# Will this change to a Trainium2 kernel pass its check?

The kernel runs 3 model parts in a row (ditxl, bertb, codegen350) on the 8 cores of one Trainium2 chip. It is written with Tile and Bass and kept as a source tree under src/, which a build step joins into one file. The check builds it, runs it in the instruction-level simulator with the race detector on, and compares the outputs with a reference. The source before the change passes.

## The change

~~~diff
--- a/src/bertb/attn.py
+++ b/src/bertb/attn.py
@@ -34,7 +34,7 @@
     return c.a.bank(3 + half)[0:MY_T, 0 : 6 * (E + 1)].rearrange("p (h e) -> p h e", h=6)
 def mix_pe(c, half):
     if half == 0:
-        c.pe.wait_ge(c.s.bv_in, 48)
+        c.pe.wait_ge(c.s.bv_in, 16)
     c.pe.wait_ge(c.s.bt_ev, 3 * half + 3)
     for s in range(3):
         for i in range(6):
--- a/src/bertb/layer.py
+++ b/src/bertb/layer.py
@@ -2,10 +2,12 @@
 from src.bertb import attn, loads, mlp, proj, qkv
 from src.codegen350 import loads as codegen, prep
 from src.ditxl import mlp as ditxl
-SENDS = 16
+SENDS = 18
 PE = "S0 S1 S2 S3 T0 S4 T1 S5 T2 X0 T3 T4 T5 X1"
 DVE = "S0 S1 S2 T0 S3 T1 S4 T2 S5 T3 X0 T4 T5 X1"
 def run(c):
+    loads.vectors(c)
+    qkv.values_sp(c)
     loads.late(c)
     codegen.run(c)
     qkv.pool(c)
@@ -23,7 +25,6 @@
     prep.keys_pe(c, range(0, 6))
     mlp.columns_pe(c)
     prep.keys_pe(c, range(6, 12))
-    qkv.values(c)
     for m in range(6):
         attn.exp_act(c, m)
     mlp.up_act(c)
--- a/src/bertb/loads.py
+++ b/src/bertb/loads.py
@@ -10,16 +10,16 @@
 def early(c):
     w = {n: c.x[f"bertb_w_{n}"][:, :].rearrange("(k p) c -> p k c", p=128) for n in ("q", "k", "v", "o", "up")}
     c.sp.wait_ge(c.s.q_pe, 10)
+    c.sp.wait_ge(c.s.m_pe, 3)
+    c.sp.wait_ge(c.s.rx_h2c, PER_SEND)
     for i, n in enumerate("qkv"):
         issue(c, AT[n], c.a["bw_qkv"][:, i, :, :], w[n])
     issue(c, AT["o"], c.a["bw_o"][:], w["o"])
-    c.sp.wait_ge(c.s.m_pe, 3)
-    c.sp.wait_ge(c.s.rx_h2, PER_SEND)
     issue(c, AT["up"], c.a["bw_up"][:], w["up"])
-def late(c):
+def vectors(c):
     for n in VECTORS:
         issue(c, AT[n], c.a[n][:], c.x[f"bertb_{KEYS[n]}"][:].partition_broadcast(MY_T))
+def late(c):
     c.sp.wait_ge(c.s.rx_k, PER_SEND)
-    c.sp.wait_ge(c.s.rx_v, PER_SEND)
     issue(c, AT["down"], c.a["bw_down"][:], c.x["bertb_w_down"][:, :].rearrange("(k p) c -> p k c", p=128))
 
--- a/src/bertb/plan.py
+++ b/src/bertb/plan.py
@@ -13,7 +13,7 @@
     ]],
     "act": [[
         ("dy_stays", (128, 1152), BF),
-        ("bxT", (128, KT * MY_T), BF), ("bqT", (128, KT, 64), BF), ("bkT", (128, KT * MY_T), BF), ("bv", (MY_T, D), BF),
+        ("bxT", (128, KT * MY_T), BF), ("bqT", (128, KT, 64), BF), ("bkT", (128, KT * MY_T), BF), ("bv", (MY_T, HEADS, E + 1), BF),
         ("bnmax", (128, 6), F32), ("brinv", (MY_T, HEADS), F32), ("bmixT", (128, KT * MY_T), BF),
         ("bx1", (MY_T, D), F32), ("bt", (MY_T, D), F32), ("bxn", (MY_T, D), BF), ("bx1T", (128, KT * MY_T), BF), ("bhidT", (128, HM * MY_T), BF),
         ("bst", (MY_T, 24), F32), ("bmv", (MY_T, 2), F32), ("brstd", (MY_T, 1), F32),
--- a/src/bertb/qkv.py
+++ b/src/bertb/qkv.py
@@ -3,7 +3,7 @@
 from src.common.arena import BF
 from src.common.blocks import by_tiles, transposes
 from src.common.stream import landed
-from src.bertb.config import CHUNK, COL_K, COL_Q, D, HEADS, KT, MY_T, SCALE
+from src.bertb.config import CHUNK, COL_K, COL_Q, D, E, HEADS, KT, MY_T, SCALE
 from src.bertb.loads import AT
 ALU = mybir.AluOpType
 def columns(c, first, n):
@@ -11,7 +11,7 @@
 def tiles(ap):
     return ap.rearrange("p (m t) -> p m t", t=MY_T)
 def v_all(c):
-    return c.a.dram("bv_dram", (8 * MY_T, D), BF)
+    return c.a.dram("bv_dram", (8 * MY_T, HEADS * (E + 1)), BF)
 def pe(c):
     a, s, pe = c.a, c.s, c.pe
     pe.wait_ge(s.f_dve, 2)
@@ -42,26 +42,26 @@
     for n in (0, 1):
         v.wait_ge(s.bq_pe, 3 + n)
         at = slice(CHUNK * n, CHUNK * n + CHUNK)
-        v.tensor_tensor(a["bv"][:, at], a.bank(3 + n)[0:MY_T, 0:CHUNK], a["bbv"][:, at], ALU.add).then_inc(s.bq_dve, 1)
+        ps, bias = (t.rearrange("p (h e) -> p h e", e=E) for t in (a.bank(3 + n)[0:MY_T, 0:CHUNK], a["bbv"][:, at]))
+        v.tensor_tensor(a["bv"][:, 6 * n : 6 * n + 6, 0:E], ps, bias, ALU.add).then_inc(s.bq_dve, 1)
     v.wait_ge(s.bq_pe, 5)
     v.wait_ge(s.b_pool, 1)
     v.scalar_tensor_tensor(a["bqT"][:, :, 0:MY_T], tiles(a.bank(2)[:, 0 : KT * MY_T]), SCALE, columns(c, COL_Q, KT), op0=ALU.mult, op1=ALU.add).then_inc(s.bq_dve, 1)
 def pool(c):
     a, s, g = c.a, c.s, c.pool
     g.memset(a["bqT"][:], 0.0)
-    g.memset(a["bv_all"][:, :, :, 64:65], 1.0).then_inc(s.b_pool, 1)
+    g.memset(a["bv"][:, :, E : E + 1], 1.0).then_inc(s.b_pool, 1)
     g.wait_ge(s.bq_dve, 2)
     exchange.gather(c, a["bkT_all"][:], a["bkT"][:], s.rx_k)
     g.wait_ge(s.bq_dve, 4)
-    exchange.send(c, v_all(c)[:, :], a["bv"][:], s.rx_v, repeat="R p f -> S (R p) f")
+    exchange.send(c, v_all(c)[:, :], a["bv"][:].rearrange("p h e -> p (h e)"), s.rx_v, repeat="R p f -> S (R p) f")
+    g.wait_ge(s.rx_k, exchange.PER_SEND)
+    g.wait_ge(s.rx_v, exchange.PER_SEND)
 def residual(c):
     a, g, s = c.a, c.pool, c.s
     g.wait_ge(*landed(c, AT["bbo"]))
     g.tensor_tensor(a["bx1"][:], a["dy"][0:MY_T, 0:D], a["bbo"][:], ALU.add).then_inc(s.b_pool, 1)
-def values(c):
-    c.act.wait_ge(c.s.rx_v, exchange.PER_SEND)
-    c.act.wait_ge(c.s.b_pool, 1)
-    for s in range(3):
-        src = v_all(c)[128 * s : 128 * s + 128, :].rearrange("p (h e) -> p h e", h=HEADS)
-        c.act.dma_start(out=c.a["bv_all"][:, s, :, 0:64], in_=src).then_inc(c.s.bv_in, 16)
+def values_sp(c):
+    c.sp.wait_ge(c.s.rx_v, exchange.PER_SEND)
+    c.sp.dma_start(out=c.a["bv_all"][:], in_=v_all(c)[:, :].rearrange("(s p) (h e) -> p s h e", p=128, h=HEADS)).then_inc(c.s.bv_in, 16)
 
--- a/src/codegen350/layer.py
+++ b/src/codegen350/layer.py
@@ -1,5 +1,5 @@
 from src.codegen350 import attn, mlp, prep, qkv
-SENDS = 18
+SENDS = 20
 def run(c):
     qkv.pool(c)
     mlp.pool(c)
--- a/src/ditxl/layer.py
+++ b/src/ditxl/layer.py
@@ -2,7 +2,7 @@
 from src.common.order import steps
 from src.bertb import loads as bertb
 from src.ditxl import attn, gates, ln1, loads, mlp, mod, proj, qkv
-SENDS = 11
+SENDS = 13
 ATTN_PE = "Q0 Q1 S0 S1 Q2 T0 S2 Q3 T1 S3 V0 V1 T2 S4 V2 V3 T3 S5 V4 V5 T4 S6 T5 S7 M X0 T6 S8 T7 S9 T8 S10 T9 S11 T10 T11 X1"
 ATTN_ACT = "Q0 E0 Q2 E1 E2 V0 V1 E3 V2 V3 E4 V4 V5 E5 E6 E7 E8 E9 E10 E11"
 ATTN_DVE = "Q1 S0 S1 T0 S2 Q3 T1 S3 T2 S4 T3 S5 T4 S6 T5 S7 M X0 T6 S8 T7 S9 T8 S10 N T9 S11 T10 T11 X1"
@@ -27,9 +27,9 @@
     gates.pool(c)
     attn.mix_send(c, 1)
     proj.pool_residual(c)
+    mlp.pad(c)
     proj.pool_rstd(c)
     proj.send(c)
-    mlp.pad(c)
     mlp.residual(c)
     mlp.down_send(c)
     c.pool.wait_ge(c.s.tx, SENDS * c.pool.remote_dma_broadcast_local_sem_inc)
--- a/src/ditxl/mlp.py
+++ b/src/ditxl/mlp.py
@@ -9,21 +9,30 @@
     return slice(CHUNK * n, CHUNK * n + CHUNK)
 def up_pe(c):
     h2 = c.a["dh2_all"][:].rearrange("p r (k t) -> p r k t", k=KT)
+    def product(n, k):
+        m, half = divmod(n, 2)
+        w = c.a["dw_up"][:, k, 128 * m : 128 * m + HT[m]]
+        return c.pe.matmul(c.a.bank(n % 8)[0 : HT[m], 0:CHUNK], w, h2[:, 4 * half : 4 * half + 4, k, :], start=k == 0, stop=k == KT - 1)
     c.pe.wait_ge(*landed(c, AT["w_up"]))
-    c.pe.wait_ge(c.s.rx_h2, exchange.PER_SEND)
+    c.pe.wait_ge(c.s.p_dve, 7)
+    c.pe.wait_ge(c.s.p_act, 2)
+    for piece, rx in enumerate((c.s.rx_h2a, c.s.rx_h2b, c.s.rx_h2c)):
+        c.pe.wait_ge(rx, exchange.PER_SEND)
+        if piece < 2:
+            for k in range(3 * piece, 3 * piece + 3):
+                for n in range(8):
+                    product(n, k)
     for n in range(10):
-        m, half = divmod(n, 2)
-        if n >= 4:
-            c.pe.wait_ge(c.s.u_act, n - 3)
-        for k in range(KT):
-            w = c.a["dw_up"][:, k, 128 * m : 128 * m + HT[m]]
-            last = c.pe.matmul(c.a.bank(n % 4)[0 : HT[m], 0:CHUNK], w, h2[:, 4 * half : 4 * half + 4, k, :], start=k == 0, stop=k == KT - 1)
+        if n >= 8:
+            c.pe.wait_ge(c.s.u_act, n - 7)
+        for k in range(6 if n < 8 else 0, KT):
+            last = product(n, k)
         last.then_inc(c.s.u_pe, 1)
 def up_act(c):
     for n in range(10):
         m, half = divmod(n, 2)
         c.act.wait_ge(c.s.u_pe, n + 1)
-        ps = c.a.bank(n % 4)[0 : HT[m], 0:CHUNK].rearrange("p (r c t) -> p r c t", r=4, c=6)
+        ps = c.a.bank(n % 8)[0 : HT[m], 0:CHUNK].rearrange("p (r c t) -> p r c t", r=4, c=6)
         out = c.a["dhidT"][0 : HT[m], m, :].rearrange("p (c r t) -> p r c t", c=6, r=8)[:, 4 * half : 4 * half + 4]
         bias = c.a["cols"][0 : HT[m], COL_UP + m : COL_UP + m + 1]
         c.act.activation(out, ps, AF.Gelu_apprx_tanh, bias=bias).then_inc(c.s.u_act, 1)
--- a/src/ditxl/proj.py
+++ b/src/ditxl/proj.py
@@ -6,6 +6,7 @@
 from src.ditxl.loads import AT
 ALU, AF = mybir.AluOpType, mybir.ActivationFunctionType
 HALVES = (range(0, 5), range(5, KT))
+PIECES = (6, 7, 4)
 def at(n):
     return slice(CHUNK * n, CHUNK * n + CHUNK)
 def tile(k):
@@ -28,12 +29,25 @@
             last = c.pe.matmul(a.bank(1 + n)[0:MY_T, 0:CHUNK], a["dmixT"][:, tile(k)], a["dw_o"][:, k, at(n)], start=k == 0, stop=k == KT - 1)
         last.then_inc(s.p_pe, 1)
     c.pe.wait_ge(s.g_act, 6)
-    for i, ks in enumerate(HALVES):
-        for k in ks:
-            if k % 3 == 0:
-                c.pe.wait_ge(s.p_dve, 3 + k // 3)
-            last = transposes(c.nc, turned(c, 6 + i, ks)[:, tile(k - ks[0])], [a["dxn2"][:, 128 * k : 128 * k + 128]], a["perm"])
+    for n in range(3):
+        c.pe.wait_ge(s.p_dve, 3 + n)
+        ins = [a["dxn2"][:, 128 * k : 128 * k + 128] for k in range(3 * n, 3 * n + 3)]
+        for i, t in enumerate(ins):
+            last = transposes(c.nc, piece_bank(c, n)[:, tile(i)], [t], a["perm"])
         last.then_inc(s.p_pe, 1)
+def piece_bank(c, n):
+    return c.a.bank16(PIECES[n])[:, 0 : 3 * MY_T]
+def piece_out(c, n):
+    a = c.a
+    (c.act if n == 1 else c.dve).wait_ge(c.s.p_pe, 6 + n)
+    for i in range(3):
+        k = 3 * n + i
+        gain, bias = a["dmod"][:, 36 + k : 37 + k], a["dmod"][:, 27 + k : 28 + k]
+        if n == 1:
+            last = c.act.activation(a["dh2T"][:, tile(k)], piece_bank(c, n)[:, tile(i)], AF.Identity, bias=bias, scale=gain)
+        else:
+            last = c.dve.tensor_scalar(a["dh2T"][:, tile(k)], piece_bank(c, n)[:, tile(i)], gain, bias, op0=ALU.mult, op1=ALU.add)
+    last.then_inc(c.s.p_act if n == 1 else c.s.p_dve, 1)
 def pool_residual(c):
     c.pool.wait_ge(c.s.g_act, 3)
     for n in ("bo", "own1", "own0"):
@@ -62,22 +76,16 @@
     v.wait_ge(s.p_pool, 2)
     for n in range(3):
         norms.shift_scale(c.nc, a["dxn2"][:, at(n)], a["dx1"][:, at(n)], mv[:, 0:1], a["drstd"][0:MY_T, 0:1]).then_inc(s.p_dve, 1)
-    v.wait_ge(s.p_pe, 6)
-    for k in HALVES[0]:
-        gain, bias = a["dmod"][:, 36 + k : 37 + k], a["dmod"][:, 27 + k : 28 + k]
-        last = v.tensor_scalar(a["dh2T"][:, tile(k)], turned(c, 6, HALVES[0])[:, tile(k)], gain, bias, op0=ALU.mult, op1=ALU.add)
-    last.then_inc(s.p_dve, 1)
+    piece_out(c, 0)
+    piece_out(c, 2)
 def act(c):
     a, s = c.a, c.s
     c.act.wait_ge(s.p_pe, 2)
     c.act.copy(a["dmixT"][:, 5 * MY_T :], turned(c, 5, HALVES[1])).then_inc(s.p_act, 1)
-    c.act.wait_ge(s.p_pe, 7)
-    for k in HALVES[1]:
-        gain, bias = a["dmod"][:, 36 + k : 37 + k], a["dmod"][:, 27 + k : 28 + k]
-        last = c.act.activation(a["dh2T"][:, tile(k)], turned(c, 7, HALVES[1])[:, tile(k - 5)], AF.Identity, bias=bias, scale=gain)
-    last.then_inc(s.p_act, 1)
+    piece_out(c, 1)
 def send(c):
-    c.pool.wait_ge(c.s.p_dve, 6)
-    c.pool.wait_ge(c.s.p_act, 2)
-    exchange.gather(c, c.a["dh2_all"][:], c.a["dh2T"][:], c.s.rx_h2)
+    for n, (sem, count, rx) in enumerate(((c.s.p_dve, 6, c.s.rx_h2a), (c.s.p_act, 2, c.s.rx_h2b), (c.s.p_dve, 7, c.s.rx_h2c))):
+        c.pool.wait_ge(sem, count)
+        at = slice(3 * MY_T * n, 3 * MY_T * n + 3 * MY_T)
+        exchange.gather(c, c.a["dh2_all"][:, :, at], c.a["dh2T"][:, at], rx)
 
~~~

## Review

Nothing has been printed yet beyond the diff, which moves loads, splits the dh2 gather into three pieces and reshapes bv. Which files lie in src/, so that the semaphores and arena plan can be opened?

~~~text
$ wc -l src/*
    1 src/NAME
   51 src/bertb/attn.py
    8 src/bertb/config.py
   36 src/bertb/layer.py
   24 src/bertb/loads.py
   63 src/bertb/mlp.py
   23 src/bertb/plan.py
   67 src/bertb/proj.py
   66 src/bertb/qkv.py
  206 src/build.py
  102 src/codegen350/attn.py
   22 src/codegen350/config.py
   22 src/codegen350/layer.py
   29 src/codegen350/loads.py
   76 src/codegen350/mlp.py
   19 src/codegen350/plan.py
   46 src/codegen350/prep.py
   52 src/codegen350/qkv.py
   44 src/common/arena.py
   18 src/common/blocks.py
   31 src/common/consts.py
   16 src/common/exchange.py
   16 src/common/norms.py
   31 src/common/order.py
    6 src/common/softmax.py
    7 src/common/stream.py
   67 src/ditxl/attn.py
   25 src/ditxl/config.py
   28 src/ditxl/gates.py
   71 src/ditxl/layer.py
   52 src/ditxl/ln1.py
   52 src/ditxl/loads.py
   90 src/ditxl/mlp.py
   73 src/ditxl/mod.py
   26 src/ditxl/plan.py
   82 src/ditxl/proj.py
   54 src/ditxl/qkv.py
    7 src/main.py
   25 src/schedule.py
 1734 total
~~~

The listing answered the question: src/ holds 39 entries, among them src/common/order.py, src/ditxl/plan.py and src/ditxl/proj.py. Hazards so far: shared PSUM banks 0 to 7, the SENDS counts, and b_pool counts. What do section, steps and Ctx in src/common/order.py do about engine order, fresh semaphores and tile tracking?

~~~text
$ cat -n src/common/order.py | sed -n '1,31p'
1	from contextlib import contextmanager
2	def steps(c, order, table):
3	    for step in order.split():
4	        f = table[step[0]]
5	        f(c, int(step[1:])) if step[1:] else f(c)
6	@contextmanager
7	def section(c, name, late=()):
8	    done = {}
9	    c.a.used.clear()
10	    with c.tc.tile_critical(name=name, done=done):
11	        yield
12	        for n, engine in (("pe", c.pe), ("act", c.act), ("dve", c.dve), ("pool", c.pool)):
13	            engine.drain().then_inc(getattr(c.s, f"end_{name}_{n}"), 1)
14	        late = {n: (sem, count) for sem, count, n in late}
15	        used = [t[:] for n, t in c.a.used.items() if n not in late] + [c.a.psum[:]]
16	        for n in ("pe", "act", "dve", "pool"):
17	            done[getattr(c.s, f"end_{name}_{n}"), 1] = used
18	        for n, key in late.items():
19	            done[key] = [c.a[n][:]]
20	class Sems:
21	    def __init__(self, tc):
22	        self.__dict__["tc"] = tc
23	    def __getattr__(self, name):
24	        self.__dict__[name] = self.tc.alloc_semaphore(f"k_{name}", fresh=name.startswith("rx"))
25	        return self.__dict__[name]
26	class Ctx:
27	    def __init__(self, tc, arena, ins):
28	        self.tc, self.nc, self.a, self.x = tc, tc.nc, arena, ins
29	        self.pe, self.act, self.dve, self.pool, self.sp = tc.nc.tensor, tc.nc.scalar, tc.nc.vector, tc.nc.gpsimd, tc.nc.sync
30	        self.s = Sems(tc)
31	        self.ring = [getattr(self.s, f"load{i}") for i in range(24)]
~~~

src/common/order.py answered: each section is one tile_critical, ended by drains on pe, act, dve and pool, and the four end semaphores release PSUM and the tiles that the section used, apart from those named in late, which have keys of their own. Which ditxl tiles share regions, according to src/ditxl/plan.py?

~~~text
$ cat -n src/ditxl/plan.py | sed -n '1,26p'
1	from src.common.arena import BF, F32
2	from src.ditxl.config import CHUNK, D, E, HID, KT, MY_E, MY_T, T
3	PLAN = {
4	    "r1": [[("dw_mod", (128, 6 * D), BF), ("dw_mod16", (16, 6 * D), BF)]],
5	    "r2": [[("dx", (128, 6, D), BF), ("dhT", (128, KT, T), BF)]],
6	    "r3": [[("dw_qkv", (128, KT, 3, MY_E), BF)]],
7	    "r4": [[("dw_o", (128, KT, D), BF)], [("drecv", (MY_T, 8, D), BF)]],
8	    "r5": [[("dw_up", (128, KT, HID), BF), ("dw_down", (128, 5, D), BF)], [("dy_all", (MY_T, 8, D), BF)]],
9	    "r6": [
10	        [("dqk", (72, 2, 2, T), BF), ("dv", (128, 6, 2, E + 1), BF), ("dpT", (128, 2, 6, T), BF), ("dp", (128, 4, T), BF)],
11	        [("dh2_all", (128, 8, KT * MY_T), BF), ("dhidT", (128, 5, T), BF), ("dsend", (128, 6, D), BF)],
12	    ],
13	    "kt": [[("dg_rep", (128, 18, MY_T), BF), ("dgap", (128, 576), BF),
14	            ("dgate2", (MY_T, D), F32), ("dgate5", (MY_T, D), F32), ("dx1", (MY_T, D), F32)]],
15	    "act": [[
16	        ("dy", (MY_T, D), BF),
17	        ("dcond", (128, 2), BF), ("dtanh", (128, 2), F32), ("dsilu", (128, 2), BF),
18	        ("dmod_part", (128, 54), F32), ("dmod_all", (128, 8, 18), F32), ("dmod_all2", (128, 8, 36), F32), ("dmod", (128, 54), F32),
19	        ("dst", (128, 6, 18), F32), ("dmv", (128, 6, 2), F32), ("drstd", (128, 6), F32), ("dnb", (128, 6), F32), ("dbq", (72, 2), F32),
20	        ("dnmax", (128, 12), F32), ("drinv", (MY_T, 16), F32), ("dbv", (128, MY_E), BF),
21	        ("dx_own", (MY_T, D), BF), ("dbo", (MY_T, D), BF), ("dbd", (MY_T, D), BF),
22	        ("dxn2", (MY_T, D), BF), ("dmix", (MY_T, 8, MY_E), BF), ("dmix_all", (MY_T, 8, MY_E), BF),
23	        ("dmixT", (128, KT * MY_T), BF), ("dh2T", (128, KT * MY_T), BF),
24	        ("dtmp", (MY_T, CHUNK), F32),
25	    ]],
26	}
~~~

The plan answered: r6 holds dh2_all and dsend over attention tiles. Which banks, counts and waits does src/ditxl/proj.py use?

~~~text
$ cat -n src/ditxl/proj.py | sed -n '1,80p'
1	from concourse import mybir
2	from src.common import exchange, norms
3	from src.common.blocks import transposes
4	from src.common.stream import landed
5	from src.ditxl.config import CHUNK, EPS, KT, MY_T
6	from src.ditxl.loads import AT
7	ALU, AF = mybir.AluOpType, mybir.ActivationFunctionType
8	HALVES = (range(0, 5), range(5, KT))
9	def at(n):
10	    return slice(CHUNK * n, CHUNK * n + CHUNK)
11	def tile(k):
12	    return slice(MY_T * k, MY_T * k + MY_T)
13	def turned(c, bank, ks):
14	    return c.a.bank16(bank)[:, 0 : MY_T * len(ks)]
15	def pe(c):
16	    a, s = c.a, c.s
17	    mix = a["dmix_all"][:].rearrange("p r f -> p (r f)")
18	    c.pe.wait_ge(s.rx_mix, 2 * exchange.PER_SEND)
19	    c.pe.wait_ge(s.t_ev, 12)
20	    for i, ks in enumerate(HALVES):
21	        transposes(c.nc, turned(c, 4 + i, ks), [mix[:, 128 * k : 128 * k + 128] for k in ks], a["id_b"]).then_inc(s.p_pe, 1)
22	    c.pe.wait_ge(s.s_exp, 12)
23	    c.pe.wait_ge(*landed(c, AT["wo"]))
24	    for n in range(3):
25	        for k in range(KT):
26	            if n == 0 and k in (0, 5):
27	                c.pe.wait_ge(s.p_act if k else s.p_dve, 1)
28	            last = c.pe.matmul(a.bank(1 + n)[0:MY_T, 0:CHUNK], a["dmixT"][:, tile(k)], a["dw_o"][:, k, at(n)], start=k == 0, stop=k == KT - 1)
29	        last.then_inc(s.p_pe, 1)
30	    c.pe.wait_ge(s.g_act, 6)
31	    for i, ks in enumerate(HALVES):
32	        for k in ks:
33	            if k % 3 == 0:
34	                c.pe.wait_ge(s.p_dve, 3 + k // 3)
35	            last = transposes(c.nc, turned(c, 6 + i, ks)[:, tile(k - ks[0])], [a["dxn2"][:, 128 * k : 128 * k + 128]], a["perm"])
36	        last.then_inc(s.p_pe, 1)
37	def pool_residual(c):
38	    c.pool.wait_ge(c.s.g_act, 3)
39	    for n in ("bo", "own1", "own0"):
40	        c.pool.wait_ge(*landed(c, AT[n]))
41	    c.pool.tensor_tensor(c.a["dx1"][:], c.a["dgate2"][:], c.a["dbo"][:], ALU.mult)
42	    c.pool.drain()
43	    c.pool.tensor_tensor(c.a["dx1"][:], c.a["dx1"][:], c.a["dx_own"][:], ALU.add).then_inc(c.s.p_pool, 1)
44	def pool_rstd(c):
45	    c.pool.wait_ge(c.s.p_dve, 2)
46	    norms.rstd(c, c.a["drstd"][0:MY_T, 0:1], c.a["dmv"][0:MY_T, 0, 1:2], EPS).then_inc(c.s.p_pool, 1)
47	def dve(c):
48	    a, s, v = c.a, c.s, c.dve
49	    v.wait_ge(s.p_pe, 1)
50	    v.tensor_copy(a["dmixT"][:, 0 : 5 * MY_T], turned(c, 4, HALVES[0])).then_inc(s.p_dve, 1)
51	    v.wait_ge(s.p_pool, 1)
52	    st, mv = a["dst"][0:MY_T, 0, :], a["dmv"][0:MY_T, 0, :]
53	    for n in range(3):
54	        v.wait_ge(s.p_pe, 3 + n)
55	        v.tensor_tensor(a["dtmp"][:], a.bank(1 + n)[0:MY_T, 0:CHUNK], a["dgate2"][:, at(n)], ALU.mult)
56	        v.drain()
57	        v.tensor_tensor(a["dx1"][:, at(n)], a["dtmp"][:], a["dx1"][:, at(n)], ALU.add)
58	        v.drain()
59	        v.bn_stats(st[:, 6 * n : 6 * n + 6], a["dx1"][:, at(n)])
60	    v.drain()
61	    v.bn_aggr(mv, st).then_inc(s.p_dve, 1)
62	    v.wait_ge(s.p_pool, 2)
63	    for n in range(3):
64	        norms.shift_scale(c.nc, a["dxn2"][:, at(n)], a["dx1"][:, at(n)], mv[:, 0:1], a["drstd"][0:MY_T, 0:1]).then_inc(s.p_dve, 1)
65	    v.wait_ge(s.p_pe, 6)
66	    for k in HALVES[0]:
67	        gain, bias = a["dmod"][:, 36 + k : 37 + k], a["dmod"][:, 27 + k : 28 + k]
68	        last = v.tensor_scalar(a["dh2T"][:, tile(k)], turned(c, 6, HALVES[0])[:, tile(k)], gain, bias, op0=ALU.mult, op1=ALU.add)
69	    last.then_inc(s.p_dve, 1)
70	def act(c):
71	    a, s = c.a, c.s
72	    c.act.wait_ge(s.p_pe, 2)
73	    c.act.copy(a["dmixT"][:, 5 * MY_T :], turned(c, 5, HALVES[1])).then_inc(s.p_act, 1)
74	    c.act.wait_ge(s.p_pe, 7)
75	    for k in HALVES[1]:
76	        gain, bias = a["dmod"][:, 36 + k : 37 + k], a["dmod"][:, 27 + k : 28 + k]
77	        last = c.act.activation(a["dh2T"][:, tile(k)], turned(c, 7, HALVES[1])[:, tile(k - 5)], AF.Identity, bias=bias, scale=gain)
78	    last.then_inc(s.p_act, 1)
79	def send(c):
80	    c.pool.wait_ge(c.s.p_dve, 6)
~~~

src/ditxl/proj.py answered: p_dve reaches 1 to 5 by mixT copy, bn_aggr and three shift_scale instructions, and banks 4 to 7 hold transposes. In the changed code piece_out 0 and piece_out 2 would bring p_dve to 6 and 7. What do pad, down_pe, residual and down_send in src/ditxl/mlp.py write and wait for, as pad moves earlier and up_pe takes all banks?

~~~text
$ cat -n src/ditxl/mlp.py | sed -n '1,80p'
1	from concourse import mybir
2	from src.common import exchange
3	from src.common.stream import landed
4	from src.ditxl.config import CHUNK, COL_UP, HT, KT, MY_T
5	from src.ditxl.loads import AT
6	ALU, AF = mybir.AluOpType, mybir.ActivationFunctionType
7	DOWN = (4, 5, 6, 7, 0, 1)
8	def at(n):
9	    return slice(CHUNK * n, CHUNK * n + CHUNK)
10	def up_pe(c):
11	    h2 = c.a["dh2_all"][:].rearrange("p r (k t) -> p r k t", k=KT)
12	    c.pe.wait_ge(*landed(c, AT["w_up"]))
13	    c.pe.wait_ge(c.s.rx_h2, exchange.PER_SEND)
14	    for n in range(10):
15	        m, half = divmod(n, 2)
16	        if n >= 4:
17	            c.pe.wait_ge(c.s.u_act, n - 3)
18	        for k in range(KT):
19	            w = c.a["dw_up"][:, k, 128 * m : 128 * m + HT[m]]
20	            last = c.pe.matmul(c.a.bank(n % 4)[0 : HT[m], 0:CHUNK], w, h2[:, 4 * half : 4 * half + 4, k, :], start=k == 0, stop=k == KT - 1)
21	        last.then_inc(c.s.u_pe, 1)
22	def up_act(c):
23	    for n in range(10):
24	        m, half = divmod(n, 2)
25	        c.act.wait_ge(c.s.u_pe, n + 1)
26	        ps = c.a.bank(n % 4)[0 : HT[m], 0:CHUNK].rearrange("p (r c t) -> p r c t", r=4, c=6)
27	        out = c.a["dhidT"][0 : HT[m], m, :].rearrange("p (c r t) -> p r c t", c=6, r=8)[:, 4 * half : 4 * half + 4]
28	        bias = c.a["cols"][0 : HT[m], COL_UP + m : COL_UP + m + 1]
29	        c.act.activation(out, ps, AF.Gelu_apprx_tanh, bias=bias).then_inc(c.s.u_act, 1)
30	def down_pe(c):
31	    c.pe.wait_ge(*landed(c, AT["w_down"]))
32	    c.pe.wait_ge(*landed(c, AT["w_down64"]))
33	    c.pe.wait_ge(c.s.u_act, 10)
34	    c.pe.wait_ge(c.s.d_pool, 2)
35	    for q in range(18):
36	        piece, n = divmod(q, 3)
37	        if q >= 6:
38	            c.pe.wait_ge(*((c.s.d_act, piece - 1) if n == 1 else (c.s.d_dve, 2 * piece - 3 + n // 2)))
39	        for m in range(5):
40	            hid = c.a["dhidT"][:, m, 128 * piece : 128 * piece + 128]
41	            last = c.pe.matmul(c.a.bank(DOWN[q % 6])[:, 0:CHUNK], hid, c.a["dw_down"][:, m, at(n)], start=m == 0, stop=m == 4)
42	        last.then_inc(c.s.d_pe, 1)
43	def down_dve(c):
44	    for q in range(18):
45	        piece, n = divmod(q, 3)
46	        if n != 1:
47	            c.dve.wait_ge(c.s.d_pe, q + 1)
48	            c.dve.tensor_copy(c.a["dsend"][:, piece, at(n)], c.a.bank(DOWN[q % 6])[:, 0:CHUNK]).then_inc(c.s.d_dve, 1)
49	def down_act(c):
50	    for piece in range(6):
51	        q = 3 * piece + 1
52	        c.act.wait_ge(c.s.d_pe, q + 1)
53	        c.act.copy(c.a["dsend"][:, piece, at(1)], c.a.bank(DOWN[q % 6])[:, 0:CHUNK]).then_inc(c.s.d_act, 1)
54	def down_send(c):
55	    for piece in range(6):
56	        c.pool.wait_ge(c.s.d_dve, 2 * piece + 2)
57	        c.pool.wait_ge(c.s.d_act, piece + 1)
58	        exchange.send(c, c.a["drecv"][piece::6, :, :], c.a["dsend"][:, piece, :], c.s.rx_rs, rearrange="R (S p) f -> S p R f")
59	def pad(c):
60	    c.pool.drain()
61	    c.pool.memset(c.a["dw_down"][64:128, 4, :], 0.0).then_inc(c.s.d_pool, 1)
62	    c.pool.wait_ge(c.s.v_pe, 4)
63	    c.pool.memset(c.a["dhidT"][64:128, 4, :], 0.0).then_inc(c.s.d_pool, 1)
64	    c.pool.drain()
65	def residual(c):
66	    c.pool.wait_ge(*landed(c, AT["bd"]))
67	    c.pool.wait_ge(c.s.p_dve, 5)
68	    c.pool.wait_ge(c.s.g_act, 6)
69	    c.pool.tensor_tensor(c.a["dgate2"][:], c.a["dgate5"][:], c.a["dbd"][:], ALU.mult)
70	    c.pool.drain()
71	    c.pool.tensor_tensor(c.a["dx1"][:], c.a["dx1"][:], c.a["dgate2"][:], ALU.add).then_inc(c.s.f_pool, 1)
72	def sum_pe(c):
73	    c.pe.wait_ge(c.s.d_dve, 12)
74	    c.pe.wait_ge(c.s.d_act, 6)
75	    c.pe.wait_ge(c.s.rx_rs, 6 * exchange.PER_SEND)
76	    for n in range(3):
77	        for r in range(8):
78	            last = c.pe.matmul(c.a.bank(2 + n)[0:MY_T, 0:CHUNK], c.a["id_b"][0:MY_T, 0:MY_T], c.a["drecv"][:, r, at(n)], start=r == 0, stop=r == 7)
79	        last.then_inc(c.s.f_pe, 1)
80	def sum_dve(c):
~~~

src/ditxl/mlp.py answered: pad writes dw_down partitions 64 to 127 and dhidT row 4, with v_pe 4 as its one semaphore wait, ahead of the dhidT memset; dhidT row 4 lies at r6 bytes 19968 to 21504, over dpT if dpT spans 7904 to 26336. Which instructions in src/ditxl/attn.py read dpT, and which increment v_pe?

~~~text
$ cat -n src/ditxl/attn.py | sed -n '1,67p'
1	from concourse import mybir
2	from src.common import exchange, softmax
3	from src.common.blocks import transposes
4	from src.ditxl.config import CHUNK, E, MY_T
5	ALU = mybir.AluOpType
6	def two_banks(c, n):
7	    return c.a.bank(2 * (n % 2), 2).rearrange("p (c s) -> p c s", c=2)[:, :, 0:CHUNK]
8	def scores_pe(c, n):
9	    h, t = divmod(n, 6)
10	    if t == 0:
11	        c.pe.wait_ge(c.s.q_act, 2 + 2 * h)
12	        c.pe.wait_ge(c.s.q_dve, 2 + 2 * h)
13	    if n >= 2:
14	        c.pe.wait_ge(c.s.s_exp, n - 1)
15	    for i in (0, 1):
16	        q, k = c.a["dqk"][:, 0, h, 128 * t : 128 * t + 128], c.a["dqk"][:, 1, h, CHUNK * i : CHUNK * i + CHUNK]
17	        last = c.pe.matmul(two_banks(c, n)[:, i, :], q, k, start=True, stop=True)
18	    last.then_inc(c.s.s_pe, 1)
19	def max_dve(c, n):
20	    c.dve.wait_ge(c.s.s_pe, n + 1)
21	    softmax.minus_max(c.nc, c.a["dnmax"][:, n : n + 1], two_banks(c, n)).then_inc(c.s.s_max, 1)
22	def exp_act(c, n):
23	    c.act.wait_ge(c.s.s_max, n + 1)
24	    if n >= 4:
25	        c.act.wait_ge(c.s.t_pe, n - 3)
26	    out = c.a["dp"][:, n % 4, :].rearrange("p (c s) -> p c s", c=2)
27	    softmax.exp(c.nc, out, two_banks(c, n), c.a["dnmax"][:, n : n + 1]).then_inc(c.s.s_exp, 1)
28	def turn_pe(c, n):
29	    c.pe.wait_ge(c.s.s_exp, n + 1)
30	    if n >= 2:
31	        c.pe.wait_ge(c.s.t_ev, n - 1)
32	    p = c.a["dp"][:, n % 4, :]
33	    transposes(c.nc, c.a.bank16(4 + n % 2)[:, 0:768], [p[:, 128 * s : 128 * s + 128] for s in range(6)], c.a["id_b"]).then_inc(c.s.t_pe, 1)
34	def turn_dve(c, n):
35	    h, t = divmod(n, 6)
36	    c.dve.wait_ge(c.s.t_pe, n + 1)
37	    src = c.a.bank16(4 + n % 2)[:, 0:768].rearrange("p (s t) -> p s t", s=6)
38	    c.dve.tensor_copy(c.a["dpT"][:, h, :, 128 * t : 128 * t + 128], src).then_inc(c.s.t_ev, 1)
39	def mix_bank(c, half):
40	    return c.a.bank(6 + half)[0:MY_T, 0 : 4 * (E + 1)].rearrange("p (j e) -> p j e", j=4)
41	def mix_pe(c, h):
42	    c.pe.wait_ge(c.s.t_ev, 6 * h + 6)
43	    c.pe.wait_ge(c.s.q_pool, 7)
44	    for half in (0, 1):
45	        if h == 1:
46	            c.pe.wait_ge(c.s.v_dve, half + 1)
47	        elif half == 1:
48	            c.pe.wait_ge(c.s.m_dve, 5)
49	        for j in range(4):
50	            at = MY_T * (4 * half + j)
51	            m = min(128, 768 - at)
52	            for s in range(6):
53	                out = c.a.bank(6 + half)[0:m, (E + 1) * j : (E + 1) * (j + 1)]
54	                last = c.pe.matmul(out, c.a["dpT"][:, h, s, at : at + m], c.a["dv"][:, s, h, :], start=s == 0, stop=s == 5)
55	        last.then_inc(c.s.v_pe, 1)
56	def mix_dve(c, h):
57	    for half in (0, 1):
58	        c.dve.wait_ge(c.s.v_pe, 2 * h + half + 1)
59	        ps, r = mix_bank(c, half), c.a["drinv"][:, 8 * h + 4 * half : 8 * h + 4 * half + 4]
60	        c.dve.reciprocal(r, ps[:, :, E])
61	        c.dve.drain()
62	        out = c.a["dmix"][:, 4 * half : 4 * half + 4, E * h : E * h + E]
63	        c.dve.tensor_tensor(out, ps[:, :, 0:E], r.unsqueeze(2).to_broadcast([MY_T, 4, E]), ALU.mult).then_inc(c.s.v_dve, 1)
64	def mix_send(c, h):
65	    c.pool.wait_ge(c.s.v_dve, 2 * h + 2)
66	    at = slice(E * h, E * h + E)
67	    exchange.all_to_all(c, c.a["dmix_all"][:, :, at], c.a["dmix"][:, :, at], c.s.rx_mix)
~~~

src/ditxl/attn.py answered: mix_pe is the reader of dpT in this file, its fourth pass brings v_pe to 4, and pad waits for that, so its dhidT memset follows those reads. A further hazard is pool's memset of bv ahead of the send that reads it. In src/bertb/qkv.py, does any wait before that send cover the increment of b_pool by the memset?

~~~text
$ cat -n src/bertb/qkv.py | sed -n '1,66p'
1	from concourse import mybir
2	from src.common import exchange
3	from src.common.arena import BF
4	from src.common.blocks import by_tiles, transposes
5	from src.common.stream import landed
6	from src.bertb.config import CHUNK, COL_K, COL_Q, D, HEADS, KT, MY_T, SCALE
7	from src.bertb.loads import AT
8	ALU = mybir.AluOpType
9	def columns(c, first, n):
10	    return c.a["cols"][:, first : first + n].unsqueeze(2).to_broadcast([128, n, MY_T])
11	def tiles(ap):
12	    return ap.rearrange("p (m t) -> p m t", t=MY_T)
13	def v_all(c):
14	    return c.a.dram("bv_dram", (8 * MY_T, D), BF)
15	def pe(c):
16	    a, s, pe = c.a, c.s, c.pe
17	    pe.wait_ge(s.f_dve, 2)
18	    x = a["dy"][0:MY_T, 0:D]
19	    transposes(c.nc, a.bank16(0)[:, 0 : KT * MY_T], [x[:, 128 * k : 128 * k + 128] for k in range(KT)], a["id_b"]).then_inc(s.bq_pe, 1)
20	    xT = [a["bxT"][:, MY_T * k : MY_T * k + MY_T] for k in range(KT)]
21	    w = a["bw_qkv"]
22	    def turned(which, bank):
23	        outs = [a.bank(bank)[:, MY_T * m : MY_T * m + MY_T] for m in range(KT)]
24	        by_tiles(c.nc, outs, lambda m, k: w[:, which, k, 128 * m : 128 * m + 128], lambda m, k: xT[k], KT).then_inc(s.bq_pe, 1)
25	    pe.wait_ge(*landed(c, AT["k"]))
26	    pe.wait_ge(s.bq_dve, 1)
27	    turned(1, 1)
28	    pe.wait_ge(*landed(c, AT["v"]))
29	    for n in (0, 1):
30	        for k in range(KT):
31	            last = pe.matmul(a.bank(3 + n)[0:MY_T, 0:CHUNK], xT[k], w[:, 2, k, CHUNK * n : CHUNK * n + CHUNK], start=k == 0, stop=k == KT - 1)
32	        last.then_inc(s.bq_pe, 1)
33	    pe.wait_ge(*landed(c, AT["q"]))
34	    turned(0, 2)
35	def dve(c):
36	    a, s, v = c.a, c.s, c.dve
37	    v.wait_ge(s.bq_pe, 1)
38	    v.tensor_copy(a["bxT"][:], a.bank16(0)[:, 0 : KT * MY_T]).then_inc(s.bq_dve, 1)
39	    v.wait_ge(s.bq_pe, 2)
40	    v.tensor_tensor(tiles(a["bkT"][:]), tiles(a.bank(1)[:, 0 : KT * MY_T]), columns(c, COL_K, KT), ALU.add).then_inc(s.bq_dve, 1)
41	    v.wait_ge(*landed(c, AT["bbv"]))
42	    for n in (0, 1):
43	        v.wait_ge(s.bq_pe, 3 + n)
44	        at = slice(CHUNK * n, CHUNK * n + CHUNK)
45	        v.tensor_tensor(a["bv"][:, at], a.bank(3 + n)[0:MY_T, 0:CHUNK], a["bbv"][:, at], ALU.add).then_inc(s.bq_dve, 1)
46	    v.wait_ge(s.bq_pe, 5)
47	    v.wait_ge(s.b_pool, 1)
48	    v.scalar_tensor_tensor(a["bqT"][:, :, 0:MY_T], tiles(a.bank(2)[:, 0 : KT * MY_T]), SCALE, columns(c, COL_Q, KT), op0=ALU.mult, op1=ALU.add).then_inc(s.bq_dve, 1)
49	def pool(c):
50	    a, s, g = c.a, c.s, c.pool
51	    g.memset(a["bqT"][:], 0.0)
52	    g.memset(a["bv_all"][:, :, :, 64:65], 1.0).then_inc(s.b_pool, 1)
53	    g.wait_ge(s.bq_dve, 2)
54	    exchange.gather(c, a["bkT_all"][:], a["bkT"][:], s.rx_k)
55	    g.wait_ge(s.bq_dve, 4)
56	    exchange.send(c, v_all(c)[:, :], a["bv"][:], s.rx_v, repeat="R p f -> S (R p) f")
57	def residual(c):
58	    a, g, s = c.a, c.pool, c.s
59	    g.wait_ge(*landed(c, AT["bbo"]))
60	    g.tensor_tensor(a["bx1"][:], a["dy"][0:MY_T, 0:D], a["bbo"][:], ALU.add).then_inc(s.b_pool, 1)
61	def values(c):
62	    c.act.wait_ge(c.s.rx_v, exchange.PER_SEND)
63	    c.act.wait_ge(c.s.b_pool, 1)
64	    for s in range(3):
65	        src = v_all(c)[128 * s : 128 * s + 128, :].rearrange("p (h e) -> p h e", h=HEADS)
66	        c.act.dma_start(out=c.a["bv_all"][:, s, :, 0:64], in_=src).then_inc(c.s.bv_in, 16)
~~~

Those lines answered no: the DVE wait on b_pool 1 stands at line 47, after both bv instructions, and pool waits only bq_dve 2 and 4 before its send, so bv's ones column reaches the send without a semaphore. What do the docs say of an engine's compute ahead of a DMA that the same engine starts?

~~~text
$ grep -rnE 'drain|same engine|same-engine|program order|in order' docs
(library or docs, not printed)
~~~

The docs listing did not settle pool memset ahead of a send. It had named 04-gpsimd-engine.md line 122 on completion. What does that passage say of a pool instruction's completion?

~~~text
$ cat -n docs/trainium-docs/engines/04-gpsimd-engine.md | sed -n '100,150p'
(library or docs, not printed)
~~~

Lines 133 to 145 of 04-gpsimd-engine.md answer in part, for raw Bass: an earlier Pool instruction's completion does not hold back the next one, and where the next reads partitions that another Q7 core wrote, the simulator's race detector reports the pair if no wait stands between. Whether a remote DMA counts alike stays open. Which docs lines describe remote_dma_broadcast or its preparation and trigger on Pool, or tile_critical?

~~~text
$ grep -rnE 'remote_dma|remote DMA|trigger_dma|DMA.{0,80}issued from.{0,80}(gpsimd|Pool)|tile_critical' docs
(library or docs, not printed)
~~~

The listing pointed to docs/trainium-docs/programming-models/02-tile.md lines 118 to 156: between the instructions of a tile_critical body Tile puts no waits, also where both run on one engine. What does the section with done= make each engine wait for at its start?

~~~text
$ cat -n docs/trainium-docs/programming-models/02-tile.md | sed -n '114,165p'
(library or docs, not printed)
~~~

02-tile.md lines 118 to 161 answer: with done= Tile lets a body instruction wait for earlier work on what it accesses, but puts no waits between the body's own instructions. Open: whether the detector orders a pool memset ahead of a send that pool itself starts. Does the run report that pair on bv, or something else?

## Verdict

1. The change gathers dh2 in three pieces, gives up_pe eight banks, moves pad and loads, and sends bv with its ones column.
2. Pad: dhidT row 4 overlaps dpT, but v_pe 4 (mlp.py line 62) follows the last reads of mix_pe (attn.py lines 54 and 55). Closed.
3. Banks: pieces 6, 7, 4 follow g_act 6 and p_dve 3; up_pe waits p_dve 7 and p_act 2; banks 0 and 1 are reused after u_act 1 and 2; down_pe waits u_act 10. Closed.
4. Ditxl sends rise by two, so SENDS becomes 13. Closed.
5. Weighs most: pool's memset formerly wrote bv_all, and ACT waited b_pool 1 before its loads. Now it writes the ones column of bv, which pool's send reads. Pool waits only bq_dve 2 and 4; DVE's wait on b_pool 1 (qkv.py line 47) comes after bq_dve 4. No drain stands between.
6. Tile adds no wait between the section's own instructions, and 04-gpsimd-engine.md says of raw Bass that one Pool instruction's completion does not hold back the next. The send can read column 64 before the memset has landed: likely a data race. Whether the detector exempts a send from that rule was not shown.

Forecast: data race.

## The check

~~~text
tile_stack_ditxl_bertb_codegen350.py: 37 modules, 1584 lines
E   concourse.bass_interp.WorkerRaceCondition: Worker process crashed during simulation: 2 (exit code 1), 3 (exit code 1), 4 (exit code 1), 5 (exit code 1), 6 (exit code 1), 7 (exit code 1), 8 (exit code 1)
E   Worker 2 raised bass_rust.RaceCondition: Single-core race (core 1)
E   READ(timed_kernel/bv_1683) without proper synchronization with prior op WRITE(timed_kernel/bv_1683) which is Pool instruction #75, but this READ is only synchronized with Pool instructions through #73.
E   Prior Instruction I-1684 :  PL Memset out=[dt.bfloat16@timed_kernel/bv_1683_set+64:[[780, 48], [65, 12]]] mode=Const constant=16256  update:S[k_b_pool]++1 layer=timed_kernel
E   Current Instruction I-1690 :  PL RemoteDMABroadcastHostgenTriggerAnt wait:S[k_bq_dve]>=4 out=[dt.bfloat16@bv_dram_set:[[1, 1], [1, 299520]]] in=[dt.bfloat16@timed_kernel/bv_1683_set:[[780, 48], [1, 780]]] contiguous_bytes=1560 remote_sem=176 remote_sem_name=k_rx_v local_sem_update=SyncUpdate(sync_type='semaphore', id=134, ant_name='k_tx', update_mode='sem-add-imm', update_value=16, update_reg=None) src_stride_d=0 src_stride_i=262144 src_stride_j=0 dst_stride_s=74880 dst_stride_i=1560 dst_stride_j=0 dim_i=48 dim_j=1 dst_shared=False cce=0 cce_dtype=0 replica_group_size=8 port_peer_only=False  layer=timed_kernel
E   Prior WRITE AP: PhysicalAccessPattern(ap=[[780, 48], [65, 12]], offset=64, dtype=dt.bfloat16, dynamic_ap_info=None, memref='timed_kernel/bv_1683', memsetref='timed_kernel/bv_1683_set', shape_register=None, bass_ap=None)
E   Current READ AP: PhysicalAccessPattern(ap=[[780, 48], [1, 780]], offset=0, dtype=dt.bfloat16, dynamic_ap_info=None, memref='timed_kernel/bv_1683', memsetref='timed_kernel/bv_1683_set', shape_register=None, bass_ap=None)
E   Shadow view of prior WRITE:1343
E   Shadow view of current READ:1381
E   Prior Instruction Traceback:
E     File "test_sim_stack_ditxl_bertb_codegen350.py", line 1161, in test_tile_stack_ditxl_bertb_codegen350
E       _rtest()
E     File "test_sim_stack_ditxl_bertb_codegen350.py", line 867, in test_tile_stack_ditxl_bertb_codegen350
E       _ret = tile_stack_ditxl_bertb_codegen350_kernel(tc, ins, outs)
E     File "src/main.py:7, in tile_stack_ditxl_bertb_codegen350_kernel
E       schedule__program(tc, ins, outs)
E     File "src/schedule.py:18, in schedule__program
E       bertb_layer__run(c)
E     File "src/bertb/layer.py:13, in bertb_layer__run
E       bertb_qkv__pool(c)
E     File "src/bertb/qkv.py:53, in bertb_qkv__pool
E       g.memset(a["bv"][:, :, bertb_config__E : bertb_config__E + 1], 1.0).then_inc(s.b_pool, 1)
E   Current Instruction Traceback:
E     File "test_sim_stack_ditxl_bertb_codegen350.py", line 1161, in test_tile_stack_ditxl_bertb_codegen350
E       _rtest()
E     File "test_sim_stack_ditxl_bertb_codegen350.py", line 867, in test_tile_stack_ditxl_bertb_codegen350
E       _ret = tile_stack_ditxl_bertb_codegen350_kernel(tc, ins, outs)
E     File "src/main.py:7, in tile_stack_ditxl_bertb_codegen350_kernel
E       schedule__program(tc, ins, outs)
E     File "src/schedule.py:18, in schedule__program
E       bertb_layer__run(c)
E     File "src/bertb/layer.py:13, in bertb_layer__run
E       bertb_qkv__pool(c)
E     File "src/bertb/qkv.py:57, in bertb_qkv__pool
E       common_exchange__send(c, bertb_qkv__v_all(c)[:, :], a["bv"][:].rearrange("p h e -> p (h e)"), s.rx_v, repeat="R p f -> S (R p) f")
E     File "src/common/exchange.py:3, in common_exchange__send
E       return c.pool.remote_dma_broadcast_einops(out, src, rx, c.s.tx, **how)
E     File "concourse/bass.py", line 830, in remote_dma_broadcast_einops
E   caused by RuntimeError: in instruction I-1690: OpDebugInfo(OpDebugInfoData { op_name: None, tensorizer_id: None, filename: Some("tile_stack_ditxl_bertb_codegen350.py"), lineno: Some(153), bass_funcname: Some("common_exchange__send"), kernel_name: Some("test_tile_stack_ditxl_bertb_codegen350:timed_kernel"), 
E   (The other workers' errors are in this exception's `raised`, and on stderr.)
1 failed
~~~

## Finding the cause

The run answered: race on bv between Pool instruction #75, the memset at src/bertb/qkv.py line 53, and the send at line 57. The run ended at that pair, so later faults are not shown. Does a wait for b_pool 1 ahead of the send let the check go on, and does it end in a pass?

The message names a READ of bv by the remote send (I-1690, qkv.py line 57) against the WRITE of bv by the memset (I-1684, line 53, Pool instruction #75); the read is synchronized with Pool only through #73. The change moved the memset of the ones column from bv_all, which pool did not send, to bv, whose columns 64, 129 and on lie inside the sent rows of 780 elements. The memset increments b_pool, but pool waits only bq_dve 2 and 4 before the send. DVE's wait for b_pool 1 stands after the increment to bq_dve 4, so it does not carry the memset to pool, and Pool order alone does not complete it. The line of the change that set it off is g.memset(a["bv"][:, :, E : E + 1], 1.0).

~~~diff
--- a/src/bertb/qkv.py
+++ b/src/bertb/qkv.py
@@ -53,6 +53,7 @@
     g.memset(a["bv"][:, :, E : E + 1], 1.0).then_inc(s.b_pool, 1)
     g.wait_ge(s.bq_dve, 2)
     exchange.gather(c, a["bkT_all"][:], a["bkT"][:], s.rx_k)
+    g.wait_ge(s.b_pool, 1)
     g.wait_ge(s.bq_dve, 4)
     exchange.send(c, v_all(c)[:, :], a["bv"][:].rearrange("p h e -> p (h e)"), s.rx_v, repeat="R p f -> S (R p) f")
     g.wait_ge(s.rx_k, exchange.PER_SEND)
~~~

With pool waiting for b_pool 1 before the send, the memset of bv is complete when the send reads it, and the race on bv should be gone. The memset waits on nothing that the send provides, so no cycle is expected. The check likely passes, though a fault hidden behind this race is possible.

~~~text
tile_stack_ditxl_bertb_codegen350.py: 37 modules, 1585 lines
Relative error of output 0 in the simulator: 2.482e-03
Relative error of output 1 in the simulator: 4.501e-03
Relative error of output 2 in the simulator: 6.046e-03
1 passed
~~~

## Why

In the changed src/bertb/qkv.py pool's memset writes the ones column of bv and increments b_pool, and pool's later send reads whole rows of bv, that column included. Ahead of the send pool waited for bq_dve 4, which DVE reaches before its own wait for b_pool 1, so that count did not carry the memset. The run raised a RaceCondition on core 1: the send's READ of bv was synchronized with Pool only through instruction #73, and the memset was #75. The one edit, a pool wait for b_pool 1 before the send, was followed by a pass.

To carry away: the send of bv raced where pool had written part of bv and waited on DVE's count but not on b_pool; it held with that wait, and before the change, when the ones memset wrote bv_all.

Read before the verdict: src/common/order.py:1-31, src/ditxl/plan.py:1-26, src/ditxl/proj.py:1-80, src/ditxl/mlp.py:1-80, src/ditxl/attn.py:1-67, src/bertb/qkv.py:1-66, docs/trainium-docs/engines/04-gpsimd-engine.md:100-150, docs/trainium-docs/programming-models/02-tile.md:114-165.
